# Will this change to a Trainium2 kernel pass its check?

The kernel runs 3 model parts in a row (gemma, jetmoe, whisper) on the 8 cores of one Trainium2 chip. It is written with Tile and Bass and kept as a source tree under src/, which a build step joins into one file. The check builds it, runs it in the instruction-level simulator with the race detector on, and compares the outputs with a reference. The source before the change passes.

## The change

~~~diff
--- a/src/common/kernel.py
+++ b/src/common/kernel.py
@@ -24,7 +24,7 @@
     def acc(self, shape, dtype=F32, ring=(0, 1, 2, 3)):
         return self.arena.bank(ring, shape, dtype)
     def fold(self, shape):
-        return self.arena.bank((4, 5), shape, F32)
+        return self.arena.bank((4,) if self.line.idle else (4, 5), shape, F32)
     def tr(self, shape, dtype=mybir.dt.bfloat16, ring=(6, 7)):
         return self.arena.bank(ring, shape, dtype)
     def evac(self, out, in_):
@@ -37,6 +37,12 @@
         pairs = list(pairs)
         for n, (lhsT, rhs) in enumerate(pairs):
             self.nc.tensor.matmul(out, lhsT, rhs, start=n == 0, stop=n == len(pairs) - 1)
+    def keep_warm(self, moving, bank):
+        out = self.arena.bank((bank,), [128, 512], F32)
+        def idle(ns):
+            for _ in range(int(0.6 * ns / 262)):
+                self.nc.tensor.matmul(out[:], self.consts.ident[:], moving, start=True, stop=True)
+        self.line.idle = idle
     def steps(self, out, pairs, columns, every=6):
         pairs = list(pairs)
         for n, (lhsT, rhs) in enumerate(pairs):
--- a/src/common/order.py
+++ b/src/common/order.py
@@ -8,6 +8,7 @@
 class Timeline:
     def __init__(self):
         self.now, self.threads, self.stalls, self.held = 0.0, [], 0.0, inf
+        self.idle = None
     def spawn(self, stage, rank, delay=0.0):
         self.threads.append([self.now + delay, rank, stage])
     def fire(self, event, delay):
@@ -24,6 +25,8 @@
             assert soon < inf, "every stage waits for an event that no stage fires"
             if soon > self.now:
                 self.stalls += soon - self.now
+                if self.idle:
+                    self.idle(soon - self.now)
                 self.now = soon
             thread = min((t for t in self.threads if self._ready(t) <= self.now), key=lambda t: t[1])
             try:
--- a/src/gemma/layer.py
+++ b/src/gemma/layer.py
@@ -20,8 +20,8 @@
         k, s = self.k, self.k.stream
         w = lambda n: s.load(f"g_{n}", [128, KT, 256], BF16, k.ins[f"gemma_w_{n}"].rearrange("(k p) f -> p k f", p=128))
         self.front.load(0)
+        self.front.load(1)
         self.wv = w("v")
-        self.front.load(1)
         self.wk, self.wq = w("k"), w("q")
         self.front.load(2)
         self.front.load(3)
--- a/src/plan.py
+++ b/src/plan.py
@@ -16,7 +16,7 @@
 EXPERT = (("m_hgT", 5120), ("m_hidT", 7040), ("m_y", 8192), ("m_act", 1280), ("w_x", 4608))
 OVERFLOW = (("o_w", 12288), ("o_pick", 3072), ("o_hgT", 4096), ("o_act", 512), ("o_hid", 256), ("o_pos", 32))
 WHISPER = (
-    ("w_hT", 1920), ("w_qT", 576), ("w_kT", 576), ("w_v", 640), ("w_sc", 1920), ("w_p", 3072), ("w_pT", 2304), ("w_mix", 640),
+    ("w_hT", 1920), ("w_qT", 576), ("w_kT", 576), ("w_v", 640), ("w_sc", 1920), ("w_p", 4608), ("w_pT", 2304), ("w_mix", 640),
     ("w_mixT", 576), ("w_part", 2560), ("w_hid", 960), ("w_small", 512), ("w_st", 64), ("w_tail", 192), ("w_mask", 384),
 )
 TRAFFIC = (("w_h", 2 * 3072), ("w_recv", 3 * 2560), ("w_every", 512))
--- a/src/schedule.py
+++ b/src/schedule.py
@@ -55,6 +55,7 @@
             k.line.spawn(moe.share(), rank=8)
             yield from gemma.outer(second, moe.take_over(second))
             yield from moe.main(lambda: rounds.open([*moe.recv, whisper.h_all[0], filled_with_zeros(every())], 6))
+            k.keep_warm(moe.hsT[0][:], 5)
             yield moe.finished[0]
             yield from whisper.main(rounds.current, moe.y1[0:64, 0, :], handed, last_round, crossing)
         every_y1, filled = [], Event()
--- a/src/whisper/cross.py
+++ b/src/whisper/cross.py
@@ -26,26 +26,33 @@
             nc.vector.reduce_max(tmp[0:TOK, h, c : c + 1], ps[0:TOK, :], axis=k.X)
         nc.vector.tensor_tensor(st[0:TOK, 0, h : h + 1], tmp[0:TOK, h, 0:1], tmp[0:TOK, h, 1:2], ALU.max)
         nc.vector.tensor_scalar(tmp[0:TOK, h, 2:3], st[0:TOK, 0, h : h + 1], -SCALE, None, ALU.mult)
-        p = weights[h] = k.place("w_p", [128, FRAMES], BF16, at=1536 * (h % 2))
+        p = weights[h] = k.place("w_p", [128, FRAMES], BF16, at=1536 * (h % 3))
         for c, ps in enumerate(halves):
             nc.scalar.activation(
                 p[0:TOK, c * 384 : c * 384 + 384], ps[0:TOK, :], ACT.Exp, scale=SCALE, bias=tmp[0:TOK, h, 2:3],
                 accum_out=tmp[0:TOK, h, c : c + 1])
         nc.vector.tensor_tensor(st[0:TOK, 1, h : h + 1], tmp[0:TOK, h, 0:1], tmp[0:TOK, h, 1:2], ALU.add)
     op = k.arena.bank((3,), [128, MINE], F32)
-    scores(0)
-    for h in range(HEADS):
-        if h + 1 < HEADS:
-            scores(h + 1)
-        else:
-            landed = exchange.gather(every[0:TOK], st[0:TOK].rearrange("p a h -> p (a h)"))
+    def values(h):
         tp = k.tr([128, RT, TOK])
         for f in range(RT):
             nc.tensor.transpose(tp[:, f, :], weights[h][0:TOK, f * 128 : f * 128 + 128], k.consts.ident[0:TOK, 0:TOK])
         pT = k.place("w_pT", [128, RT, TOK], BF16, at=1152 * (h % 2))
-        k.evac(pT[:], tp[:])
-        k.matmuls(op[0:TOK, h * 64 : h * 64 + 64], ((pT[:, f, :], v[:, f, h * 64 : h * 64 + 64]) for f in range(RT)))
-        yield 2500
+        k.evac(pT[:, 0:3, :], tp[:, 0:3, :])
+        k.evac(pT[:, 3:6, :], tp[:, 3:6, :])
+        return lambda: k.matmuls(op[0:TOK, h * 64 : h * 64 + 64], ((pT[:, f, :], v[:, f, h * 64 : h * 64 + 64]) for f in range(RT)))
+    scores(0)
+    scores(1)
+    yield 600, 800
+    for h in range(HEADS):
+        product = values(h)
+        if h + 2 < HEADS:
+            scores(h + 2)
+        if h + 2 == HEADS:
+            landed = exchange.gather(every[0:TOK], st[0:TOK].rearrange("p a h -> p (a h)"))
+        yield 700, 300
+        product()
+        yield 400
     landed()
     scale = shares(k, st, every)
     mix = k.place("w_mix", [128, MINE], BF16)
~~~

## Review

The diff enlarges w_p in WHISPER from 3072 to 4608 bytes in src/plan.py, so every later whisper tile moves by 1536 bytes. Where do the WHISPER tiles lie, which other groups share those bytes, and what checks the total size?

~~~text
$ cat -n src/plan.py | sed -n '1,60p'
1	from src.common.arena import KB, SBUF_BYTES
2	CONSTS = (
3	    ("c_ramp", 1024), ("c_row", 32), ("c_ident", 256), ("c_ident32", 512), ("c_fold", 480), ("c_fold0", 480), ("c_fold1", 480),
4	    ("c_same", 512), ("vec_cols", 256), ("w_rows", 256), ("w_cols", 384), ("w_bv", 640), ("w_bias", 2304),
5	)
6	ROWS = (
7	    ("g_own", 3072), ("g_x1", 6144), ("g_y0", 3072), ("g_gain", 1536), ("g_row", 256), ("g_h", 1536), ("g_shard", 1152), ("row_junk", 768), ("row_sum", 1536),
8	    ("g_stat", 32),
9	)
10	SLOTS = (("m_small", 512), ("m_pick", 1280), ("m_scaled", 1280), ("m_back", 1024), ("m_hsT0", 1024), ("m_hsT1", 1024))
11	ATTENTION = (
12	    ("g_qT", 2048), ("g_kT", 2048), ("g_v", 2048), ("g_mixT", 2048), ("cosT", 2048), ("sinT", 2048), ("cos_in", 1024), ("sin_in", 1024),
13	    ("g_rot", 4096), ("g_th", 3072), ("g_p", 3072), ("g_pT", 1536), ("g_cs", 1024), ("g_soft", 128),
14	)
15	FFN = (("g_hid", 9216), ("g_gelu", 4096), ("gap", 8320), ("m_tri", 512), ("m_hs", 832), ("m_silu", 1408))
16	EXPERT = (("m_hgT", 5120), ("m_hidT", 7040), ("m_y", 8192), ("m_act", 1280), ("w_x", 4608))
17	OVERFLOW = (("o_w", 12288), ("o_pick", 3072), ("o_hgT", 4096), ("o_act", 512), ("o_hid", 256), ("o_pos", 32))
18	WHISPER = (
19	    ("w_hT", 1920), ("w_qT", 576), ("w_kT", 576), ("w_v", 640), ("w_sc", 1920), ("w_p", 3072), ("w_pT", 2304), ("w_mix", 640),
20	    ("w_mixT", 576), ("w_part", 2560), ("w_hid", 960), ("w_small", 512), ("w_st", 64), ("w_tail", 192), ("w_mask", 384),
21	)
22	TRAFFIC = (("w_h", 2 * 3072), ("w_recv", 3 * 2560), ("w_every", 512))
23	def stack(spans, base, items):
24	    for name, size in items:
25	        spans[name] = (base, size)
26	        base += (size + 31) // 32 * 32
27	    return base
28	def sbuf_map():
29	    s = {}
30	    at = 0
31	    for items in (CONSTS, ROWS, SLOTS, (("w_ckT", 4608), ("w_cv", 3840), ("send", 9216), ("recv", 18432))):
32	        at = stack(s, at, items)
33	    regions = (
34	        ((("g_hT", 18432),), (("m_h_all", 18432),), (("m_recv", 16384),), TRAFFIC),
35	        (ATTENTION, FFN, EXPERT, WHISPER, (("c_tmp", 1024), ("c_tmp2", 32))),
36	    )
37	    for region in regions:
38	        at = max(stack(s, at, items) for items in region)
39	    s["c_mask"] = (s["m_hsT0"][0], 1536)
40	    s["vec_rows"] = (s["send"][0], 256)
41	    s["m_send"] = (s["send"][0], 16384)
42	    s["w_h0"] = (s["g_x1"][0], 3072)
43	    stack(s, s["m_hidT"][0], OVERFLOW)
44	    s["m_hT"], s["m_yT"] = (s["m_y"][0], 8192), (s["m_hgT"][0], 5120)
45	    s["every_y1"] = (s["send"][0], 9216 + 18432)
46	    s["g_junk"] = (s["send"][0] + 4608, 4608)
47	    s["ring"] = (at, (SBUF_BYTES - at) // 64 * 64)
48	    return s
~~~

The WHISPER tiles share a base with ATTENTION, FFN and EXPERT, so w_part, w_small, w_st, w_tail and w_mask move higher inside the bytes of m_y; no size check appears beyond the ring span. Who places the tiles named w_*, m_y, gap, m_act and o_*, and who calls fold?

~~~text
$ grep -rnE '"(w_(hT|qT|kT|v|sc|p|pT|mix|mixT|part|hid|small|st|tail|mask|x)|m_y|m_yT|m_hT|gap|m_act|m_hidT|m_hgT|o_w|o_pick|o_hgT)"|\.fold\(|\.idle|\.bank\(|y1\b' src
src/jetmoe/experts.py:24:        t = k.place("m_act", [128, CAP], F32, at=640 * (f % 2))
src/jetmoe/layer.py:15:        self.y1 = k.place("g_own", [PARTS, TT, WIDTH], BF16)
src/jetmoe/layer.py:56:        hgT = k.place("m_hgT", [128, KT, CAP], BF16)
src/jetmoe/layer.py:57:        hid = k.place("m_hidT", [128, FT, CAP], BF16)
src/jetmoe/layer.py:58:        yT = k.place("m_yT", [128, KT, CAP], BF16)
src/jetmoe/layer.py:59:        y = [k.place("m_y", [128, D], BF16, at=4096 * m) for m in range(2)]
src/jetmoe/layer.py:77:        ps = k.fold([128, WIDTH])[0:PARTS, :]
src/jetmoe/layer.py:78:        rows.fold(k, ps, self.recv[i], BLOCKS, WIDTH, D)
src/jetmoe/layer.py:79:        k.nc.vector.tensor_tensor(self.y1[0:PARTS, i, :], ps, self.gemma.rows.y0[0:PARTS, i, :], ALU.add)
src/jetmoe/overflow.py:16:    pick, scaled, back = (k.place("o_pick", wide, BF16, at=1024 * n) for n in range(3))
src/jetmoe/overflow.py:24:    hgT = k.place("o_hgT", [128, KT, PASS], BF16)
src/jetmoe/overflow.py:26:        ps = k.fold([128, PASS])
src/jetmoe/overflow.py:31:        w = [k.place("o_w", [128, KT, 128], BF16, at=4096 * n) for n in range(2)]
src/jetmoe/overflow.py:35:        down = k.place("o_w", [128, D], BF16, at=8192)
src/jetmoe/overflow.py:37:        ps = k.fold([128, 2, PASS])
src/jetmoe/overflow.py:47:    yT, y = k.place("o_w", [128, KT, PASS], BF16), k.place("o_w", [128, D], BF16, at=4096)
src/jetmoe/shared.py:14:    hT = k.place("m_hT", [128, KT, 128], BF16, at=4096 * (i % 2))
src/whisper/selfattn.py:14:    m = k.place("w_mask", [128, TOK], F32)
src/whisper/selfattn.py:19:    qT = steps.heads_T(k, hT, w["q"], cols["b_q"], "w_qT")
src/whisper/selfattn.py:20:    kT = steps.heads_T(k, hT, w["k"], cols["b_k"], "w_kT")
src/whisper/selfattn.py:22:    sc = k.place("w_sc", [128, HEADS, TOK], F32)
src/whisper/selfattn.py:23:    p = k.place("w_p", [128, HEADS, TOK], BF16)
src/whisper/selfattn.py:24:    st = k.place("w_small", [128, 4, 8], F32)
src/whisper/selfattn.py:34:    v = k.place("w_v", [128, MINE], BF16)
src/whisper/selfattn.py:46:    pT = k.place("w_pT", [128, HEADS, TOK], BF16)
src/whisper/selfattn.py:49:    mixT = k.place("w_mixT", [128, 3, TOK], BF16)
src/whisper/cross.py:15:    qT = steps.heads_T(k, hT, wq, cols["b_cq"], "w_qT")
src/whisper/cross.py:17:    st = k.place("w_st", [128, 2, 8], F32)
src/whisper/cross.py:19:    tmp = k.place("w_small", [128, 8, 4], F32)
src/whisper/cross.py:23:        halves = [k.arena.bank((0, 1, 2, 4), [128, 384], F32) for _ in range(2)]
src/whisper/cross.py:29:        p = weights[h] = k.place("w_p", [128, FRAMES], BF16, at=1536 * (h % 2))
src/whisper/cross.py:35:    op = k.arena.bank((3,), [128, MINE], F32)
src/whisper/cross.py:45:        pT = k.place("w_pT", [128, RT, TOK], BF16, at=1152 * (h % 2))
src/whisper/cross.py:51:    mix = k.place("w_mix", [128, MINE], BF16)
src/whisper/cross.py:56:    k.mixT = k.place("w_mixT", [128, 3, TOK], BF16)
src/whisper/cross.py:65:    other = k.place("w_tail", [128, 2, 8], F32)
src/whisper/cross.py:69:    t = k.place("w_tail", [128, 4, 8], F32, at=64)
src/whisper/layer.py:49:    def main(self, exchange, y1, handed, last_round, crossing):
src/whisper/layer.py:53:        xs = [k.place("w_x", [128, WIDTH], F32, at=1536 * (i % 3))[0:PARTS, :] for i in range(4)]
src/whisper/layer.py:57:            nc.vector.tensor_copy(xs[0][0:p, a:b], y1[0:p, a:b])
(66 lines in all)
~~~

The list names fold users at src/jetmoe/layer.py:77 and src/jetmoe/overflow.py:26 and 37, and cross.py:23 draws bank 4 as well; y1 lies in g_own, outside m_y. How does the arena release a place or a bank, and does anything there check what is still live? The imported module is src/common/arena.

~~~text
$ grep -rnE '.*' src/common/arena.py
1:import concourse.bass as bass
2:from concourse import mybir
3:F32 = mybir.dt.float32
4:BF16 = mybir.dt.bfloat16
5:I32 = mybir.dt.int32
6:KB = 1024
7:SBUF_BYTES = 206 * KB
8:BANK = 2 * KB
9:def width(dtype):
10:    return 2 if dtype == BF16 else 4
11:class Arena:
12:    def __init__(self, tc, stack, spans):
13:        self.tc, self.spans = tc, spans
14:        self.pool = stack.enter_context(tc.tile_pool(name="arena", bufs=1))
15:        self.banks = stack.enter_context(tc.tile_pool(name="banks", bufs=1, space=bass.MemoryType.PSUM))
16:        self.turn = {}
17:        self.count = 0
18:    def place(self, name, shape, dtype, at=0):
19:        offset, size = self.spans[name]
20:        need = width(dtype)
21:        for n in shape[1:]:
22:            need *= n
23:        assert at + need <= size, f"{name}: {at} + {need} > {size}"
24:        assert offset + size <= SBUF_BYTES, f"{name} ends at {offset + size}"
25:        return self.raw(name, shape, dtype, offset + at)
26:    def raw(self, name, shape, dtype, offset):
27:        self.count += 1
28:        full = [128, *shape[1:]]
29:        t = self.pool.tile(full, dtype, name=f"{name}_{self.count}", offset=offset)
30:        return t
31:    def bank(self, ring, shape, dtype=F32):
32:        i = self.turn.get(ring, 0)
33:        self.turn[ring] = i + 1
34:        self.count += 1
35:        return self.banks.tile([128, *shape[1:]], dtype, name=f"ps{self.count}", offset=ring[i % len(ring)] * BANK)
~~~

The fold users in src/jetmoe/layer.py and the schedule hunk in the diff meet: keep_warm is called after moe.main and before moe.finished[0]. Which stages are still running then?

~~~text
$ cat -n src/schedule.py | sed -n '20,80p'
20	            rows = out[i * 128 : (i + 1) * 128, b * WIDTH : b * WIDTH + w].rearrange("(r a) n -> a r n", a=16)
21	            k.nc.sync.dma_start(out=rows, in_=every[b * 16 : b * 16 + 16, :, i, 0:w])
22	    yield 0
23	def run(tc, ins, outs):
24	    with ExitStack() as stack:
25	        k = Kernel(tc, stack, sbuf_map(), ins, outs)
26	        k.line = Timeline()
27	        gemma, whisper = Gemma(k), Whisper(k)
28	        gemma.load_vectors()
29	        gemma.load()
30	        whisper.memory.load()
31	        gemma.rows.load()
32	        slots = Slots(k)
33	        whisper.load_vectors()
34	        gemma.load_ffn()
35	        moe = JetMoe(k, gemma)
36	        moe.load()
37	        whisper.load()
38	        every = k.stream.later("every", [128, 8, 4, WIDTH], BF16)
39	        rounds = k.exchange
40	        def filled_with_zeros(t):
41	            for r in range(8):
42	                k.nc.gpsimd.memset(t[:, r], 0.0)
43	            y0_room.append(t)
44	            return t
45	        y0_room = []
46	        def main():
47	            gemma.prepare()
48	            yield from gemma.attend(rounds.open([*gemma.recv[0:4], gemma.hT], 8), whisper.memory.turn())
49	            yield from whisper.remember(gemma.cols[:, 54:57])
50	            slots.make(k)
51	            moe.slots = slots
52	            whisper.prepare()
53	            yield from gemma.inner()
54	            second = rounds.open([*gemma.recv[4:8], moe.h_all], 8)
55	            k.line.spawn(moe.share(), rank=8)
56	            yield from gemma.outer(second, moe.take_over(second))
57	            yield from moe.main(lambda: rounds.open([*moe.recv, whisper.h_all[0], filled_with_zeros(every())], 6))
58	            yield moe.finished[0]
59	            yield from whisper.main(rounds.current, moe.y1[0:64, 0, :], handed, last_round, crossing)
60	        every_y1, filled = [], Event()
61	        def room_for_y1():
62	            yield moe.finished[3]
63	            every_y1.append(k.place("every_y1", [128, 8, 4, WIDTH], BF16))
64	            for r in range(8):
65	                k.nc.vector.memset(every_y1[0][:, r], 0.0)
66	                yield 0, 500
67	            k.line.fire(filled, 0)
68	        def handed():
69	            k.line.spawn(room_for_y1(), rank=4)
70	            k.line.spawn(collected(k, rounds.current, gemma.rows.y0, y0_room[0], outs[0]), rank=4, delay=5000)
71	        def last_round():
72	            yield filled
73	            rounds.open([*whisper.buffers, *every_y1], SENDS + 1)
74	        def crossing():
75	            k.line.spawn(collected(k, rounds.current, moe.y1, every_y1[0], outs[1]), rank=4)
76	        k.line.spawn(main(), rank=5)
77	        with tc.manual_schedule(engines={E.PE, E.Pool, E.Activation, E.DVE}):
78	            k.line.run()
79	            rounds.close()
80	        print(f"PE timeline: {k.line.now / 1e3:.0f} us, waiting {k.line.stalls / 1e3:.0f} us")
~~~

The arena, lines 18 to 35, checks spans only, so overlap is left to Tile; schedule.py:55-58 spawns moe.share before main waits on moe.finished[0], with finished[3] waited on during whisper. Open: bank 5 shared with the idle out tile, hsT[0] overwritten, w_mask moved higher within m_y, the load order. Who draws banks or rings, and who touches hsT?

~~~text
$ grep -rnE 'ring=|\.bank\(|\.acc\(.*\(|hsT|c_mask|finished|\.raw\(|c_tmp|fold\(' src
src/jetmoe/layer.py:14:        self.hsT = [k.place(f"m_hsT{m}", [128, 512], BF16) for m in range(2)]
src/jetmoe/layer.py:17:        self.finished = [Event() for _ in range(TT)]
src/jetmoe/layer.py:49:                yield from shared.back(k, hs, i - 1, self.hsT)
src/jetmoe/layer.py:52:        yield from shared.back(k, hs, TT - 1, self.hsT)
src/jetmoe/layer.py:71:            yield from combine.tile(k, i, self.slots, y, self.hsT, self.sd, self.send[i])
src/jetmoe/layer.py:77:        ps = k.fold([128, WIDTH])[0:PARTS, :]
src/jetmoe/layer.py:78:        rows.fold(k, ps, self.recv[i], BLOCKS, WIDTH, D)
src/jetmoe/layer.py:81:        k.line.fire(self.finished[i], 0)
src/jetmoe/overflow.py:26:        ps = k.fold([128, PASS])
src/jetmoe/overflow.py:29:    sums = [k.acc([128, 4, PASS]) for _ in range(4)]
src/jetmoe/overflow.py:37:        ps = k.fold([128, 2, PASS])
src/jetmoe/shared.py:34:def back(k, hs, i, hsT):
src/jetmoe/shared.py:38:        k.evac(hsT[m][0:n, i * 128 : (i + 1) * 128], ps[0:n, m, :])
src/jetmoe/combine.py:4:def tile(k, i, slots, y, hsT, sd, send):
src/jetmoe/combine.py:9:        k.matmuls(ps[:], [(hsT[0][:, at], sd[:, cut]), (slots.back[:, i, :], y[0][:, cut]), (hsT[1][0:BOTH, at], y[1][0:BOTH, cut])])
src/whisper/cross.py:23:        halves = [k.arena.bank((0, 1, 2, 4), [128, 384], F32) for _ in range(2)]
src/whisper/cross.py:35:    op = k.arena.bank((3,), [128, MINE], F32)
src/whisper/steps.py:49:    out = k.fold([128, WIDTH])[0:PARTS, :]
src/whisper/steps.py:51:        rows.fold(k, out, recv, BLOCKS, WIDTH, D)
src/schedule.py:58:            yield moe.finished[0]
src/schedule.py:62:            yield moe.finished[3]
src/gemma/stages.py:21:        ps = self.k.fold([128, WIDTH])[0:PARTS, :]
src/gemma/stages.py:22:        rows.fold(self.k, ps, recv, BLOCKS, WIDTH, D)
src/gemma/attention.py:7:    m = k.place("c_mask", [128, 384], F32)
src/common/arena.py:25:        return self.raw(name, shape, dtype, offset + at)
src/common/stream.py:18:        return lambda: self.arena.raw(name, shape, dtype, at)
src/common/stream.py:29:        return self.arena.raw(name, shape, dtype, self._take(shape, dtype))
src/common/rows.py:14:def fold(k, out, recv, blocks, width, columns):
src/common/consts.py:7:        ramp_i = place("c_tmp", [128, 256], I32)
src/common/consts.py:11:        row_i = place("c_tmp2", [128, 4], I32)
src/common/kernel.py:24:    def acc(self, shape, dtype=F32, ring=(0, 1, 2, 3)):
src/common/kernel.py:25:        return self.arena.bank(ring, shape, dtype)
src/common/kernel.py:26:    def fold(self, shape):
src/common/kernel.py:27:        return self.arena.bank((4, 5), shape, F32)
src/common/kernel.py:28:    def tr(self, shape, dtype=mybir.dt.bfloat16, ring=(6, 7)):
src/common/kernel.py:29:        return self.arena.bank(ring, shape, dtype)
src/common/kernel.py:38:        for n, (lhsT, rhs) in enumerate(pairs):
src/common/kernel.py:39:            self.nc.tensor.matmul(out, lhsT, rhs, start=n == 0, stop=n == len(pairs) - 1)
src/common/kernel.py:42:        for n, (lhsT, rhs) in enumerate(pairs):
src/common/kernel.py:43:            self.nc.tensor.matmul(out, lhsT, rhs, start=n == 0, stop=n == len(pairs) - 1)
(43 lines in all)
~~~

In the diff's new fold, the folds drawn once line.idle is set share bank 4 with cross.py:23, and the grep shows no ring apart from fold's (4, 5) that contains bank 5. Does a yield separate fold at line 77 from the add at line 79, and what writes m_y until when?

~~~text
$ cat -n src/jetmoe/layer.py | sed -n '36,90p'
36	            yield from rows.rms(k, h[0:PARTS, :], x, g.rows.st[4 + i], CUTS, D, EPS)
37	            arrived = round2.gather_rows(self.h_all[:, i, :], h[0:PARTS, :], BLOCKS)
38	            k.line.hold()
39	            yield 100, GATHERED
40	            arrived()
41	            k.line.fire(self.ready[i], 0)
42	        return stage
43	    def share(self):
44	        k, hs = self.k, None
45	        for i in range(TT):
46	            yield self.ready[i]
47	            hT = yield from shared.turned(k, self.h_all, i, self.gain)
48	            if hs is not None:
49	                yield from shared.back(k, hs, i - 1, self.hsT)
50	            hs = yield from shared.product(k, hT, i, self.w, self.slots)
51	        yield 0, 800
52	        yield from shared.back(k, hs, TT - 1, self.hsT)
53	        k.line.fire(self.shared, 0)
54	    def main(self, round3):
55	        k = self.k
56	        hgT = k.place("m_hgT", [128, KT, CAP], BF16)
57	        hid = k.place("m_hidT", [128, FT, CAP], BF16)
58	        yT = k.place("m_yT", [128, KT, CAP], BF16)
59	        y = [k.place("m_y", [128, D], BF16, at=4096 * m) for m in range(2)]
60	        yield self.ready[TT - 1]
61	        yield from dispatch.taken(k, self.h_all, self.slots, self.gain, hgT)
62	        yield self.shared
63	        for send in self.send:
64	            k.nc.gpsimd.memset(send[:], 0.0)
65	        overflow.add(k, self.slots, self.h_all, self.gain, self.send)
66	        shared.load_rest(k, y[1])
67	        yield from experts.hidden(k, hgT, self.blocks, hid)
68	        yield from experts.shrink(k, hid, self.down, yT, y)
69	        exchange = round3()
70	        for i in range(TT):
71	            yield from combine.tile(k, i, self.slots, y, self.hsT, self.sd, self.send[i])
72	            landed = exchange.scatter(self.recv[i][:], self.send[i][:])
73	            k.line.spawn(self.finish(i, landed), rank=1 if i == 0 else 4, delay=SCATTERED)
74	    def finish(self, i, landed):
75	        k = self.k
76	        landed()
77	        ps = k.fold([128, WIDTH])[0:PARTS, :]
78	        rows.fold(k, ps, self.recv[i], BLOCKS, WIDTH, D)
79	        k.nc.vector.tensor_tensor(self.y1[0:PARTS, i, :], ps, self.gemma.rows.y0[0:PARTS, i, :], ALU.add)
80	        yield 800
81	        k.line.fire(self.finished[i], 0)
~~~

Lines 77 to 79 of jetmoe/layer.py hold no yield, so that fold is issued with its reader at once; lines 70-73 finish the readers of y and hsT in program order before keep_warm. The other fold drawn once line.idle is set is at whisper/steps.py:49. Is there a yield while its bank 4 tile is live?

~~~text
$ cat -n src/whisper/steps.py | sed -n '1,75p'
1	from src.common import rows
2	from src.common.arena import BF16, F32
3	from src.common.kernel import ACT, ALU
4	from src.whisper.config import BLOCKS, CHUNK, CUTS, D, EPS, KT, PARTS, TILES, TOK, WIDTH
5	def statistics(k, x, st):
6	    nc, p = k.nc, PARTS
7	    junk = k.place("row_junk", [128, WIDTH], BF16)
8	    nc.scalar.activation(junk[0:p, :], x, ACT.Square, accum_out=st[0:p, 0:1])
9	    nc.vector.reduce_sum(st[0:p, 1:2], x, axis=k.X)
10	    yield 100, 700
11	    ps = k.tr([128, 2], F32)
12	    nc.tensor.matmul(ps[0:p, 0:2], k.consts.same_row[0:p, 0:p], st[0:p, 0:2], start=True, stop=True)
13	    mean, r, square = st[0:p, 4:5], st[0:p, 5:6], st[0:p, 6:7]
14	    nc.vector.tensor_scalar(mean, ps[0:p, 1:2], 1.0 / D, None, ALU.mult)
15	    nc.vector.tensor_tensor(square, mean, mean, ALU.mult)
16	    nc.vector.tensor_scalar(r, ps[0:p, 0:1], 1.0 / D, EPS, ALU.mult, ALU.add)
17	    nc.vector.tensor_tensor(r, r, square, ALU.subtract)
18	    nc.scalar.activation(r, r, ACT.Sqrt)
19	    nc.vector.reciprocal(r, r)
20	def normed(k, x, st, h):
21	    yield from statistics(k, x, st)
22	    k.nc.vector.tensor_scalar(h, x, st[0:PARTS, 4:5], st[0:PARTS, 5:6], ALU.subtract, ALU.mult)
23	def turned(k, h_all, gain, bias):
24	    nc = k.nc
25	    ps = k.tr([128, KT, TOK])
26	    for kt in range(KT):
27	        nc.tensor.transpose(ps[:, kt, :], h_all[0:TOK, kt * 128 : kt * 128 + 128], k.consts.ident[0:TOK, 0:TOK])
28	    hT = k.place("w_hT", [128, KT, TOK], BF16)
29	    wide = [128, KT, TOK]
30	    nc.vector.tensor_tensor(hT[:], ps[:], gain.unsqueeze(2).broadcast_to(wide), ALU.mult)
31	    nc.vector.tensor_tensor(hT[:], hT[:], bias.unsqueeze(2).broadcast_to(wide), ALU.add)
32	    return hT
33	def heads_T(k, hT, w, bias, name):
34	    out = k.place(name, [128, 3, TOK], BF16)
35	    ps = k.acc([128, 3, TOK])
36	    for m, (at, n) in enumerate(TILES):
37	        k.matmuls(ps[0:n, m, :], ((w[:, kt, at : at + n], hT[:, kt, :]) for kt in range(KT)))
38	        k.nc.vector.tensor_scalar(out[0:n, m, :], ps[0:n, m, :], bias[0:n, m : m + 1], None, ALU.add)
39	    return out
40	def product(k, pairs_of, columns):
41	    part = k.place("w_part", [128, columns], BF16)
42	    k.nc.gpsimd.memset(part[TOK:128, :], 0.0)
43	    for c in range(0, columns, CHUNK):
44	        ps = k.acc([128, CHUNK])
45	        k.matmuls(ps[0:TOK, :], pairs_of(c, CHUNK))
46	        k.evac(part[0:TOK, c : c + CHUNK], ps[0:TOK, :])
47	    return part
48	def summed(k, recv, columns):
49	    out = k.fold([128, WIDTH])[0:PARTS, :]
50	    if columns == D:
51	        rows.fold(k, out, recv, BLOCKS, WIDTH, D)
52	        return out
53	    pieces = [(0, 0, 384, 0), (1, 0, 256, 0), (1, 256, 384, 1), (2, 0, 384, 1), (3, 0, 128, 1)]
54	    for n, (b, a, e, half) in enumerate(pieces):
55	        at = b * WIDTH + a - 640 * half
56	        k.nc.tensor.matmul(
57	            out[:, a:e], k.consts.fold_at(16 * b, PARTS, half), recv[:, at : at + e - a], start=n == 0, stop=n == len(pieces) - 1)
58	    return out
~~~

steps.summed at lines 48-58 has no yield of its own and returns its bank tile to a caller, so the question stays open at that caller. The grep placed Whisper.main at whisper/layer.py:49. Does it yield, or start cross attention, between summed and the last reader of out?

~~~text
$ cat -n src/whisper/layer.py | sed -n '28,105p'
28	        self.k.line.fire(self.remembered, 0)
29	    def gathered(self, exchange, n, x, st, gain, bias, sent=None):
30	        k = self.k
31	        h = k.place("g_h", [128, WIDTH], BF16, at=768 * (n % 2))[0:PARTS, :]
32	        yield from steps.normed(k, x, st, h)
33	        landed = exchange.gather_rows(self.h_all[n][:], h, BLOCKS)
34	        if sent:
35	            sent()
36	        yield 0, GATHERED
37	        landed()
38	        k.hT = steps.turned(k, self.h_all[n], gain, bias)
39	        yield 1500
40	    def scattered(self, exchange, n, part, columns, x, bias, new):
41	        k = self.k
42	        landed = exchange.scatter(self.recv[n][:, 0:columns], part[:])
43	        k.nc.gpsimd.tensor_tensor(new, x, bias[0:PARTS, :], ALU.add)
44	        yield 0, SCATTERED
45	        landed()
46	        ps = steps.summed(k, self.recv[n], columns)
47	        k.nc.vector.tensor_tensor(new, ps, new, ALU.add)
48	        yield 1500
49	    def main(self, exchange, y1, handed, last_round, crossing):
50	        k, c = self.k, self.cols
51	        nc = k.nc
52	        mask = selfattn.mask(k)
53	        xs = [k.place("w_x", [128, WIDTH], F32, at=1536 * (i % 3))[0:PARTS, :] for i in range(4)]
54	        st = [k.place("g_row", [128, 8], F32, at=32 * i) for i in range(3)]
55	        nc.vector.memset(xs[0], 0.0)
56	        for p, a, b in CUTS:
57	            nc.vector.tensor_copy(xs[0][0:p, a:b], y1[0:p, a:b])
58	        yield from self.gathered(exchange, 0, xs[0], st[0], c["g_a"], c["b_a"], handed)
59	        yield from selfattn.attend(k, k.hT, self.w, c, mask)
60	        yield from last_round()
61	        exchange = k.exchange.current
62	        part = steps.product(k, selfattn.pairs(k, k.mixT, self.wo), 640)
63	        yield from self.scattered(exchange, 0, part, 640, xs[0], self.bias["b_o"], xs[1])
64	        yield from self.gathered(exchange, 1, xs[1], st[1], c["g_c"], c["b_c"])
65	        crossing()
66	        yield from cross.attend(k, k.hT, self.wcq, c, self.memory.kT, self.memory.v, exchange, self.every)
67	        part = steps.product(k, selfattn.pairs(k, k.mixT, self.wco), D)
68	        yield from self.scattered(exchange, 1, part, D, xs[1], self.bias["b_co"], xs[2])
69	        yield from self.gathered(exchange, 2, xs[2], st[2], c["g_m"], c["b_m"])
70	        hid = ffn.hidden(k, k.hT, self.up, c["b_up"])
71	        part = steps.product(k, ffn.pairs(hid, self.down), D)
72	        yield from self.scattered(exchange, 2, part, D, xs[2], self.bias["b_down"], xs[3])
73	        y2 = k.place("g_h", [128, WIDTH], BF16)[0:PARTS, :]
74	        nc.vector.tensor_copy(y2, xs[3])
75	        landed = exchange.gather_rows(self.h_all[0][:], y2, BLOCKS)
76	        yield 0, GATHERED
77	        landed()
78	        nc.sync.dma_start(out=k.outs[2][:, :], in_=self.h_all[0][0:96, 0:D])
~~~

Whisper.scattered at lines 46-47 reads the fold at once, so the single bank 4 closes there; line 53 already places xs[3] over xs[0] early, which likely makes hazards follow accesses. Still open: cross.py's gather now falls at another time beside collected, spawned by crossing at line 65. How does the exchange pair sends with semaphores, buffers and waits?

~~~text
$ grep -rnE '.*' src/common/exchange.py
1:from concourse import mybir
2:from concourse.replica_groups import get_cc_xor_peer_info
3:Pool = mybir.EngineType.Pool
4:ALL = [list(range(8))]
5:SCATTER = "R (S a) d -> S (R a) d"
6:GATHER = "R p f -> S p R f"
7:GATHER_ROWS = "R (b a) n -> S (R a) (b n)"
8:class Round:
9:    def __init__(self, tc, cc):
10:        self.tc, self.cc, self.free = tc, cc, list(cc.sems)
11:    def _send(self, out, in_, **pattern):
12:        sem = self.free.pop(0)
13:        n = self.cc.remote_dma_broadcast_einops(out, in_, remote_sem=sem, **pattern)
14:        return lambda: self.cc.wait_inc(sem, n, acquire=[out])
15:    def scatter(self, recv, send):
16:        return self._send(recv, send, rearrange=SCATTER, sizes={"S": 8})
17:    def gather(self, every, mine):
18:        return self._send(every, mine, repeat=GATHER)
19:    def gather_rows(self, every, mine, blocks):
20:        return self._send(every, mine, repeat=GATHER_ROWS, sizes={"b": blocks})
21:    def to_first(self, every, mine):
22:        sem = self.free.pop(0)
23:        for arm in self.tc.SwitchCoreId([Pool]):
24:            rank = arm.logical % 8
25:            peers = {r: get_cc_xor_peer_info(arm.logical, rank ^ r, node_id_4=arm.node_id_4) for r in range(8) if r != rank}
26:            if rank:
27:                to = peers[0]
28:                self.cc.remote_dma(
29:                    every[:, rank], mine, remote_sem=sem, pid=to.peer_pid, routing_id=to.peer_routing_id, dma_engine_mask=to.peer_dma_mask)
30:            else:
31:                self.cc.wait_entry_barrier(synchronizes=[every])
32:                self.cc.wait_inc(sem, sum(p.peer_dma_mask.bit_count() for p in peers.values()), acquire=[every])
33:class Exchange:
34:    def __init__(self, tc):
35:        self.tc, self.context = tc, None
36:    def open(self, outs, sends):
37:        self.close()
38:        self.context = self.tc.collective(replica_groups=ALL, shared_outs=[t[:, :] if len(t.shape) == 2 else t[:] for t in outs], sems=sends)
39:        self.current = Round(self.tc, self.context.__enter__())
40:        return self.current
(45 lines in all)
~~~

Exchange lines 11-14 pop one semaphore per send, and its wait names that semaphore with the count of that send, so moving the gather reuses no count. Open: the diff's swap of front.load(1) with the wv load in gemma/layer.py, through stream.load. How does src/common/stream.py choose the ring offset, the queue and the waits of a load?

~~~text
$ grep -rnE '.*' src/common/stream.py
1:from src.common.arena import width
2:SEMAPHORES = 12
3:PACKET = 13000
4:class Stream:
5:    def __init__(self, tc, arena, span):
6:        self.tc, self.nc, self.arena = tc, tc.nc, arena
7:        self.base, self.size = arena.spans[span]
8:        self.cursor, self.turn = 0, 0
9:        self.sems = [tc.alloc_semaphore(f"stream{n}") for n in range(SEMAPHORES)]
10:    def restart(self):
11:        self.cursor = 0
12:    def room(self, name, shape, dtype):
13:        t = self._next(name, shape, dtype)
14:        self.nc.vector.memset(t[0:1, 0, 0:1], 0.0)
15:        return t
16:    def later(self, name, shape, dtype):
17:        at = self._take(shape, dtype)
18:        return lambda: self.arena.raw(name, shape, dtype, at)
19:    def _take(self, shape, dtype):
20:        need = width(dtype)
21:        for n in shape[1:]:
22:            need *= n
23:        need = (need + 63) // 64 * 64
24:        if self.cursor + need > self.size:
25:            self.cursor = 0
26:        self.cursor += need
27:        return self.base + self.cursor - need
28:    def _next(self, name, shape, dtype):
29:        return self.arena.raw(name, shape, dtype, self._take(shape, dtype))
30:    def load(self, name, shape, dtype, *sources):
31:        t = self._next(name, shape, dtype)
32:        sem = self.sems[self.turn % len(self.sems)]
33:        self.turn += 1
34:        done = {}
35:        with self.tc.tile_critical(name="stream", done=done):
36:            n = 0
37:            for s in sources:
38:                out, in_ = (s[0](t), s[1]) if isinstance(s, tuple) else (t[: shape[0]], s)
39:                for a, b in self._pieces(in_, dtype):
40:                    self.nc.sync.dma_start(out=out[:, a:b], in_=in_[:, a:b]).then_inc(sem, 16)
(50 lines in all)
~~~

The swap in the diff concerns front.load(1) and wv; the answer from stream.py decides how far offsets shift. Which definition does front.load have, which tiles does it use, and who reads self.front or wv afterwards in src/gemma?

~~~text
$ grep -rnE 'front|def load|stream\.|s\.load|dma_start|\bgap\b|wv\b|\.later' src/gemma
src/gemma/stages.py:14:    def load(self):
src/gemma/layer.py:3:from src.gemma import attention, ffn, front, qkv, stages
src/gemma/layer.py:9:        self.front, self.rows = front.Front(k), stages.Rows(k)
src/gemma/layer.py:19:    def load(self):
src/gemma/layer.py:21:        w = lambda n: s.load(f"g_{n}", [128, KT, 256], BF16, k.ins[f"gemma_w_{n}"].rearrange("(k p) f -> p k f", p=128))
src/gemma/layer.py:22:        self.front.load(0)
src/gemma/layer.py:23:        self.wv = w("v")
src/gemma/layer.py:24:        self.front.load(1)
src/gemma/layer.py:26:        self.front.load(2)
src/gemma/layer.py:27:        self.front.load(3)
src/gemma/layer.py:28:        self.front.room()
src/gemma/layer.py:29:        self.wo = s.load("g_o", [128, 2, D], BF16, k.ins["gemma_w_o"].rearrange("(k p) d -> p k d", p=128))
src/gemma/layer.py:30:    def load_vectors(self):
src/gemma/layer.py:31:        self.gains = front.gains(self.k)
src/gemma/layer.py:34:        self.cols = front.columns(self.k, self.gains)
src/gemma/layer.py:36:    def load_ffn(self):
src/gemma/layer.py:39:        k, f = self.k, self.front
src/gemma/layer.py:55:            yield from qkv.values(k, self.wv, f.xT[0], i, self.v)
src/gemma/layer.py:64:            yield from qkv.values(k, self.wv, f.xT[1], i, self.v)
src/gemma/front.py:12:    def load(self, i):
src/gemma/front.py:13:        self.x.append(self.k.stream.load("x", [128, D], BF16, self.k.ins["gemma_x"][i * 128 : (i + 1) * 128, :]))
src/gemma/front.py:15:        self.xT = [self.k.stream.room("xT", [128, KT, 256], BF16) for _ in range(2)]
src/gemma/front.py:37:        nc.scalar.dma_start(out=rows[at : at + n, :], in_=ins[name][0 : n * 128].rearrange("(k p) -> k p", p=128))
src/gemma/front.py:38:    nc.scalar.dma_start(out=rows[56:57, 0:64], in_=ins["whisper_b_ck"][256:320].rearrange("(o d) -> o d", o=1))
src/gemma/ffn.py:13:def load_hidden(k):
src/gemma/ffn.py:19:            pair.append(k.stream.load(f"g_{name}", [128, KT, 384], BF16, src))
src/gemma/ffn.py:22:def load_down(k):
src/gemma/ffn.py:24:    blocks = [k.stream.load("g_down", [128, FT, CHUNK], BF16, src[:, :, n : n + CHUNK]) for n in range(0, D, CHUNK)]
src/gemma/qkv.py:10:        nc.scalar.dma_start(out=raw[:], in_=k.ins[f"gemma_{name}"].rearrange("(i p) e -> p i e", p=128))
~~~

Stream lines 19-39 give consecutive offsets and semaphores by turn; swapping x and wv, whose shapes differ, moves both to other offsets and exchanges their two of the 12 semaphores. The gemma lines show one load helper for both, but the wait after then_inc at line 40 was not shown. What does stream.py wait for before a semaphore serves another load?

~~~text
$ cat -n src/common/stream.py | sed -n '30,50p'
30	    def load(self, name, shape, dtype, *sources):
31	        t = self._next(name, shape, dtype)
32	        sem = self.sems[self.turn % len(self.sems)]
33	        self.turn += 1
34	        done = {}
35	        with self.tc.tile_critical(name="stream", done=done):
36	            n = 0
37	            for s in sources:
38	                out, in_ = (s[0](t), s[1]) if isinstance(s, tuple) else (t[: shape[0]], s)
39	                for a, b in self._pieces(in_, dtype):
40	                    self.nc.sync.dma_start(out=out[:, a:b], in_=in_[:, a:b]).then_inc(sem, 16)
41	                    n += 1
42	            done[(sem, 16 * n)] = [t]
43	        return t
44	    @staticmethod
45	    def _pieces(source, dtype):
46	        rows = source.shape[1]
47	        if len(source.shape) < 3:
48	            return [(0, rows)]
49	        step = max(1, PACKET // (8 * source.shape[2] * width(dtype)))
50	        return [(a, min(a + step, rows)) for a in range(0, rows, step)]
~~~

Stream lines 35-42 record each load's own semaphore and piece count; they do not show the wait before reuse, which lies in tile_critical and stays open. Bank 4, bank 5 and hsT close on read lines; cross.attend was seen only in the diff and in single grep lines, and Tile's tracking was not read. Does the changed kernel pass its check?

## Verdict

1. The change adds idle matmuls in bank 5, limits later folds to bank 4, gives w_p three slots, delays cross products, and swaps two loads.
2. Folds alternated between banks 4 and 5. jetmoe/layer.py:77-79 and whisper/layer.py:46-47 issue fold and reader without a yield, and steps.py:48-58 has none. The scores helper in the diff, ring (0, 1, 2, 4), shows no yield, so bank 4 is likely ordered by access.
3. No listed ring except fold's old one holds bank 5. jetmoe/layer.py:70-73 issues the combines that read hsT before keep_warm; the idle matmuls only read hsT.
4. The diff gives w_p 4608 bytes, three times 1536. The WHISPER tiles sum to 18432, below the 20352 where m_y ends; w_x starts at 21632. w_mask stays in y[1], whose combines are issued earlier. values(h) reads slot h % 3 before scores(h + 2) writes another slot.
5. The gather falls at h + 2 == HEADS, after the last scores call. exchange.py:11-14 gives each send its own semaphore and wait.
6. The swap moves both loads to other ring offsets and exchanges their semaphores (stream.py:19-42). Reuse of a semaphore by a later load rests on tile_critical, which was not read. This open risk weighs most, but both orders use the same rotation, so a failure is unlikely. The kernel likely passes.

Forecast: passes.

## The check

~~~text
tile_stack_gemma_jetmoe_whisper.py: 34 modules, 1534 lines
Relative error of output 0 in the simulator: 6.394e-03
Relative error of output 1 in the simulator: 7.468e-03
Relative error of output 2 in the simulator: 9.029e-03
1 passed
~~~

## What the pass rests on

The check passed with one test and output errors up to 9.029e-03, so the kernel does pass. The fold choice in src/common/kernel.py, bank 4 alone once idle is set, keeps folds off the idle tile's bank 5. How does Tile release a tile when another is placed over it at the same offset?

~~~text
$ grep -rnE '(overlap|release|lifetime|last use|slot).*(offset|tile|pool)|waiting for tile slot' docs
(library or docs, not printed)
~~~

Beside the release rules, the changed fold and keep_warm in src/common/kernel.py decide the other side. What are the exact lines of fold and of the idle closure now, and does the closure keep one tile for every call?

~~~text
$ cat -n src/common/kernel.py | sed -n '18,55p'
18	        self.exchange = Exchange(tc)
19	        self.consts = Consts(tc.nc, self.arena)
20	        self.pool_id = tc.nc.gpsimd.partition_id()
21	        self.flip = 0
22	    def place(self, name, shape, dtype, at=0):
23	        return self.arena.place(name, shape, dtype, at)
24	    def acc(self, shape, dtype=F32, ring=(0, 1, 2, 3)):
25	        return self.arena.bank(ring, shape, dtype)
26	    def fold(self, shape):
27	        return self.arena.bank((4,) if self.line.idle else (4, 5), shape, F32)
28	    def tr(self, shape, dtype=mybir.dt.bfloat16, ring=(6, 7)):
29	        return self.arena.bank(ring, shape, dtype)
30	    def evac(self, out, in_):
31	        self.flip += 1
32	        if self.flip % 2:
33	            self.nc.scalar.copy(out, in_)
34	        else:
35	            self.nc.vector.tensor_copy(out, in_)
36	    def matmuls(self, out, pairs):
37	        pairs = list(pairs)
38	        for n, (lhsT, rhs) in enumerate(pairs):
39	            self.nc.tensor.matmul(out, lhsT, rhs, start=n == 0, stop=n == len(pairs) - 1)
40	    def keep_warm(self, moving, bank):
41	        out = self.arena.bank((bank,), [128, 512], F32)
42	        def idle(ns):
43	            for _ in range(int(0.6 * ns / 262)):
44	                self.nc.tensor.matmul(out[:], self.consts.ident[:], moving, start=True, stop=True)
45	        self.line.idle = idle
46	    def steps(self, out, pairs, columns, every=6):
47	        pairs = list(pairs)
48	        for n, (lhsT, rhs) in enumerate(pairs):
49	            self.nc.tensor.matmul(out, lhsT, rhs, start=n == 0, stop=n == len(pairs) - 1)
50	            if n % every == every - 1 and n < len(pairs) - 1:
51	                yield mm(every, columns)
52	        yield mm((len(pairs) - 1) % every + 1, columns)
~~~

kernel.py lines 40-45 show that the idle closure reuses one tile, out, for every call, and fold at line 27 avoids its bank. The grep pointed to docs/trainium-docs/programming-models/02-tile.md, line 48, on tiles placed by hand. What happens there when an older tile is written again after a newer one took its bytes?

~~~text
$ cat -n docs/trainium-docs/programming-models/02-tile.md | sed -n '46,68p'
(library or docs, not printed)
~~~

02-tile.md line 48 says that the first write of a tile placed on used bytes waits for the last use of the tiles written there before, and the idle closure's out tile is used over and over. Does the build refuse the kernel when fold keeps bank 5 in its ring after keep_warm has taken it?

Restricting fold to bank 4 while line.idle is set keeps the fold tiles off the bytes of out, the one bank 5 tile that each idle matmul writes. With the ring (4, 5) kept, some fold at jetmoe/layer.py:77 or whisper/steps.py:49 takes bank 5 between two idle matmuls. Its first write would wait for the last use of out, while later idle matmuls stand behind it in the manual order of PE. Tile's scheduler should find that cycle at the build.

~~~diff
--- a/src/common/kernel.py
+++ b/src/common/kernel.py
@@ -24,7 +24,7 @@
     def acc(self, shape, dtype=F32, ring=(0, 1, 2, 3)):
         return self.arena.bank(ring, shape, dtype)
     def fold(self, shape):
-        return self.arena.bank((4,) if self.line.idle else (4, 5), shape, F32)
+        return self.arena.bank((4, 5), shape, F32)
     def tr(self, shape, dtype=mybir.dt.bfloat16, ring=(6, 7)):
         return self.arena.bank(ring, shape, dtype)
     def evac(self, out, in_):
~~~

The build should stop with a deadlock from Tile's scheduler: a PE matmul of a fold likely waits for the bank 5 slot held by the idle tile, whose later matmuls wait behind it on PE. The cores should never run.

~~~text
tile_stack_gemma_jetmoe_whisper.py: 34 modules, 1534 lines
E   concourse.bass_interp.DeadlockException: Deadlock detected!
E   Tile ps720_5909 (needed by I-5910, InstMatmult from src/common/rows.py:17) is waiting for a slot of tag 'offset=10240 bytes=2048 bufs=1 align_bytes=32' of pool 'banks' (bufs=1); all of that tag's slots are held by ps708_5880.
E   If the tiles on a line above must be live at the same time, raise bufs= for their tag or give some of them another tag.
E   If tiles on the same bytes must be live at the same time, give one of them other bytes, for example with offset= or a larger ring window.
Core 0 deadlocked waiting for tile slot ps720_5909 (space=PSUM, bytes=262144, tag=Some("offset=10240 bytes=2048 bufs=1 align_bytes=32_banks_98")) in I-5910
(cores stuck: [0]; every core's waits and its program are in check.log)
1 failed
~~~

## Why

In src/common/kernel.py, keep_warm takes one bank 5 tile, out, and every idle matmul writes it; once line.idle is set, fold draws bank 4 alone. The changed kernel passed. By docs/trainium-docs/programming-models/02-tile.md, a hand-placed tile (offset=) gets its first write after the last use of whatever tiles were written on those bytes before. With fold's ring put back to (4, 5), Tile's scheduler deadlocked at the build: a matmul from src/common/rows.py:17 waited for offset 10240, bank 5, held by ps708_5880, likely out, whose next matmuls likely stood behind it. The runs do not isolate the w_p slots, the moved gather or the swapped loads. In these runs, folds on banks 4 and 5 held with no idle tile on bank 5, failed beside one that matmuls kept writing, and held beside it on bank 4 alone.

Read before the verdict: src/plan.py:1-60, src/schedule.py:20-80, src/jetmoe/layer.py:36-90, src/whisper/steps.py:1-75, src/whisper/layer.py:28-105, src/common/stream.py:30-50.
